# Will this change to a Trainium2 kernel pass its check?

The kernel runs 3 model parts in a row (olmo, olmoed, whisper) on the 8 cores of one Trainium2 chip. It is written with Tile and Bass and kept as a source tree under src/, which a build step joins into one file. The check builds it, runs it in the instruction-level simulator with the race detector on, and compares the outputs with a reference. The source before the change passes.

## The change

~~~diff
--- a/src/common/heads.py
+++ b/src/common/heads.py
@@ -29,8 +29,8 @@
         return y
     def run(self, x, w, names, r=None, before=None):
         self.names = names
-        yield from self.project(x, w, r, before)
-        yield from self.norm_factors(x, w["v"])
+        yield from self.project(x, w, before)
+        yield from self.norm_factors(x, w["v"], r)
         yield from self.weigh()
         heads = []
         for g in range(self.n):
--- a/src/common/layout.py
+++ b/src/common/layout.py
@@ -27,7 +27,7 @@
     ],
 ]
 SMALL = [
-    [("ss_all", 512), ("rows_0", 512), ("rows_1", 512), ("ss", 32), ("factors", 32), ("scales", 32), ("top", 32), ("r", 32), ("factor", 32)],
+    [("ss_all", 512), ("rows_0", 512), ("rows_1", 512), ("ss", 32), ("factors", 32), ("scales", 32), ("top", 32), ("r", 32), ("factor", 32), ("share", 32)],
     [("rows_0", 512), ("top", 32), ("merge_top", 96), ("merge_sum", 96), ("merge_w", 160), ("merge_s", 160), ("merge_r", 96)],
 ]
 GLU = [("clamped", 1024), ("sig", 1024), ("pre", 1024), ("hid", 512), ("hidT_0", 512), ("hidT_1", 512)]
--- a/src/common/queries.py
+++ b/src/common/queries.py
@@ -1,7 +1,6 @@
 from dataclasses import dataclass
 from src.common.consts import ACT, ALU, CORES, F32, P
 from src.common.exchange import ON_ROWS
-from src.common.norms import inverse_root
 from src.common.rope import rotate
 @dataclass
 class HeadsConfig:
@@ -25,18 +24,17 @@
         for j, b in enumerate(blocks):
             self.nc.tensor.transpose(bank[:, j, :], b, self.lane.consts.ident[:])
         return bank
-    def project(self, x, w, r, before):
+    def project(self, x, w, before):
         nc, lane = self.nc, self.lane
         self.ss, self.rot = lane.sb("ss", [P, 2 * self.n], F32), []
         for g in range(self.n):
             yield from before and before(g) or ()
             qk = self.bank(f"qk{g}", [P, 512])
             project(nc, x[g], w["qk"], qk)
-            self.r = r and (yield from r)
             junk = lane.sb("rope_b", [P, 256])
             for i in range(2):
                 out = self.ss[:, 2 * g + i : 2 * g + i + 1]
-                nc.scalar.activation(junk[:], qk[:, 256 * i : 256 * (i + 1)], ACT.Square, scale=1.0 if r is None else self.r, accum_out=out)
+                nc.scalar.activation(junk[:], qk[:, 256 * i : 256 * (i + 1)], ACT.Square, accum_out=out)
             self.rot.append(rotate(lane, qk[:], *self.tables[g](), g))
             yield 4200, 0
     def project_values(self, x, w):
@@ -44,7 +42,7 @@
             v = self.bank(f"v{g}", [P, 256])
             project(self.nc, x[g], w, v)
             self.nc.scalar.activation(self.values[g][:], v[:], ACT.Copy, scale=1.0 if self.r is None else self.r)
-    def norm_factors(self, x, wv):
+    def norm_factors(self, x, wv, r):
         nc, lane, n, c = self.nc, self.lane, self.n, self.lane.consts
         rows = self.bank("row", [2 * n, P])
         nc.tensor.matmul(rows[:], self.ss[:], c.ident32[:], start=True, stop=True)
@@ -53,6 +51,7 @@
         phase, ss = lane.phase, self.names[0]
         phase.gather(ss, mine[:], ON_ROWS)
         lane.close(ss)
+        self.r = r and (yield from r)
         self.project_values(x, wv)
         qT = self.turn("qT", [self.rot[g][:, h, :] for g in range(n) for h in range(2)])
         self.qT = lane.sb("qT", [P, 2 * n, P])
@@ -61,7 +60,12 @@
         total = self.bank("row", [P, 2 * n])
         nc.tensor.matmul(total[:], phase[ss][:], c.pick[2 * n][:], start=True, stop=True)
         f, self.scales = lane.sb("factors", [P, 2 * n], F32), lane.sb("scales", [P, 2, n], F32)
-        inverse_root(lane, f[:], total[:], 2048, self.cfg.eps)
+        share = 1.0 / 2048
+        if self.r is not None:
+            share = lane.sb("share", [P, 1], F32)
+            nc.vector.scalar_tensor_tensor(share[:], self.r, 1.0 / 2048, self.r, op0=ALU.mult, op1=ALU.mult)
+        nc.scalar.activation(f[:], total[:], ACT.Ln, scale=share if self.r is None else share[:], bias=c.eps(self.cfg.eps))
+        nc.scalar.activation(f[:], f[:], ACT.Exp, scale=-0.5)
         if self.r is not None:
             nc.vector.tensor_scalar(f[:], f[:], self.r, None, op0=ALU.mult)
         for g in range(n):
--- a/src/olmoed/stages.py
+++ b/src/olmoed/stages.py
@@ -8,7 +8,10 @@
 def scaled_input(arena, x, gain):
     h = arena.sb("hT_2", [P, 16, P])
     for k in range(16):
-        arena.nc.scalar.mul(h[:, k, :], x[:, k, :], gain[:, k : k + 1])
+        if k % 2:
+            arena.nc.scalar.mul(h[:, k, :], x[:, k, :], gain[:, k : k + 1])
+        else:
+            arena.nc.vector.tensor_scalar(h[:, k, :], x[:, k, :], gain[:, k : k + 1], None, op0=ALU.mult)
     return h
 def input_factor(lane, x):
     nc, c = lane.nc, lane.consts
--- a/src/whisper/block.py
+++ b/src/whisper/block.py
@@ -52,7 +52,7 @@
     def attend(self):
         lane, nc, v = self.lane, self.nc, self.vec
         h = layer_norm(lane, self.x, self.sums, v("g_a"), v("b_a"))
-        yield 300, 2400
+        yield 300, 0
         heads = yield from self_attention(lane, h, self.wt, {"q": v("b_q"), "k": v("b_k")}, self.bias_v, self.q_self, (0, 1, 2, 3, 7))
         y = yield from project_heads(lane, heads, self.wt["o"])
         for k in ("q", "k", "v"):
--- a/src/whisper/selfattn.py
+++ b/src/whisper/selfattn.py
@@ -16,7 +16,7 @@
     for j in range(c.KT):
         nc.tensor.matmul(values[:], x(j), w["v"][j], start=j == 0, stop=j == c.KT - 1)
     nc.vector.tensor_tensor(v[:], values[:], bias_v[:T], op=ALU.add)
-    yield 5000, 500
+    yield 5000, 0
     s = arena.bank(banks[3], [T, c.HEADS, T])
     for j in range(c.HEADS):
         rows = P if j < 4 else 64
@@ -24,10 +24,10 @@
         nc.tensor.matmul(s[:, j, :], q[:rows, j, :], kT[:rows, j // 2, :], start=False, stop=True)
     top, shifted, e = lane.sb("top", [T, c.HEADS], F32), lane0(arena, "shifted", [T, c.HEADS, T], F32), lane0(arena, "weights", [T, c.HEADS, T])
     shifted_exponentials(nc, e[:], shifted[:], s[:], top[:], c.SCALE)
-    yield 700, 1800
+    yield 700, 0
     eT = lane0(arena, "weightsT", [T, c.HEADS, T])
     flip(arena, banks[4], [e[:, j, :] for j in range(c.HEADS)], eT[:], nc.scalar.copy)
-    yield 300, 500
+    yield 300, 0
     sums, mix = arena.bank(banks[0], [P, c.HEADS, T]), arena.bank(banks[1], [P, c.HEADS, T])
     nc.tensor.matmul(sums[:].rearrange("p h t -> p (h t)"), k.ones[:T, :], eT[:].rearrange("p h t -> p (h t)"), start=True, stop=True)
     for j in range(c.HEADS):
~~~

## Review

The diff moves the evaluation of r in src/common/queries.py from project to norm_factors and adds a tile "share". Where does the r generator run in the unchanged file relative to the bank named "row"?

~~~text
$ cat -n src/common/queries.py | sed -n '1,80p'
1	from dataclasses import dataclass
2	from src.common.consts import ACT, ALU, CORES, F32, P
3	from src.common.exchange import ON_ROWS
4	from src.common.norms import inverse_root
5	from src.common.rope import rotate
6	@dataclass
7	class HeadsConfig:
8	    eps: float
9	    scale: float
10	    gap: int
11	    gap_mix: int
12	    banks: dict
13	def project(nc, hT, w, bank):
14	    for k in range(16):
15	        nc.tensor.matmul(bank[:], hT[:, k, :], w[k], start=k == 0, stop=k == 15)
16	    w.done()
17	class Projected:
18	    def __init__(self, lane, cfg, tables, kT, values):
19	        self.lane, self.cfg, self.tables, self.kT, self.values = lane, cfg, tables, kT, values
20	        self.nc, self.n = lane.nc, len(tables)
21	    def bank(self, name, shape, dtype=F32):
22	        return self.lane.arena.bank(self.cfg.banks[name], shape, dtype)
23	    def turn(self, name, blocks):
24	        bank = self.lane.arena.bank(self.cfg.banks[name], [P, len(blocks), P], blocks[0].dtype)
25	        for j, b in enumerate(blocks):
26	            self.nc.tensor.transpose(bank[:, j, :], b, self.lane.consts.ident[:])
27	        return bank
28	    def project(self, x, w, r, before):
29	        nc, lane = self.nc, self.lane
30	        self.ss, self.rot = lane.sb("ss", [P, 2 * self.n], F32), []
31	        for g in range(self.n):
32	            yield from before and before(g) or ()
33	            qk = self.bank(f"qk{g}", [P, 512])
34	            project(nc, x[g], w["qk"], qk)
35	            self.r = r and (yield from r)
36	            junk = lane.sb("rope_b", [P, 256])
37	            for i in range(2):
38	                out = self.ss[:, 2 * g + i : 2 * g + i + 1]
39	                nc.scalar.activation(junk[:], qk[:, 256 * i : 256 * (i + 1)], ACT.Square, scale=1.0 if r is None else self.r, accum_out=out)
40	            self.rot.append(rotate(lane, qk[:], *self.tables[g](), g))
41	            yield 4200, 0
42	    def project_values(self, x, w):
43	        for g in range(self.n):
44	            v = self.bank(f"v{g}", [P, 256])
45	            project(self.nc, x[g], w, v)
46	            self.nc.scalar.activation(self.values[g][:], v[:], ACT.Copy, scale=1.0 if self.r is None else self.r)
47	    def norm_factors(self, x, wv):
48	        nc, lane, n, c = self.nc, self.lane, self.n, self.lane.consts
49	        rows = self.bank("row", [2 * n, P])
50	        nc.tensor.matmul(rows[:], self.ss[:], c.ident32[:], start=True, stop=True)
51	        mine = lane.sb("ss_rows", [2 * n, P], F32)
52	        nc.scalar.copy(mine[:], rows[:])
53	        phase, ss = lane.phase, self.names[0]
54	        phase.gather(ss, mine[:], ON_ROWS)
55	        lane.close(ss)
56	        self.project_values(x, wv)
57	        qT = self.turn("qT", [self.rot[g][:, h, :] for g in range(n) for h in range(2)])
58	        self.qT = lane.sb("qT", [P, 2 * n, P])
59	        nc.vector.tensor_copy(self.qT[:], qT[:])
60	        yield 500, self.cfg.gap
61	        total = self.bank("row", [P, 2 * n])
62	        nc.tensor.matmul(total[:], phase[ss][:], c.pick[2 * n][:], start=True, stop=True)
63	        f, self.scales = lane.sb("factors", [P, 2 * n], F32), lane.sb("scales", [P, 2, n], F32)
64	        inverse_root(lane, f[:], total[:], 2048, self.cfg.eps)
65	        if self.r is not None:
66	            nc.vector.tensor_scalar(f[:], f[:], self.r, None, op0=ALU.mult)
67	        for g in range(n):
68	            k = self.rot[g][:, 2:, :]
69	            nc.vector.tensor_scalar(k, k, f[:, 2 * g + 1 : 2 * g + 2], None, op0=ALU.mult)
70	        for i, s in enumerate((self.cfg.scale, -self.cfg.scale)):
71	            nc.gpsimd.tensor_scalar(self.scales[:, i, :], f[:, 0::2], s, None, op0=ALU.mult)
~~~

Line 35 drove r after the qk matmuls, inside the loop over groups, and lines 49 to 61 use bank "row" twice, so the diff places r between the uses, after the gather. Following scaled_input and input_factor from the diff: what does the r generator issue, which collective or bank does it use, and is ALU imported?

~~~text
$ cat -n src/olmoed/stages.py | sed -n '1,75p'
1	import concourse.bass as bass
2	from src.common.consts import ACT, ALU, CORES, F32, P
3	from src.common.glu import glu
4	from src.common.heads import Heads, parts
5	from src.common.norms import inverse_root, own_part, send_own
6	from src.common.reduce import partials_part, send_partials, sum_received
7	from src.olmoed import config, plan
8	def scaled_input(arena, x, gain):
9	    h = arena.sb("hT_2", [P, 16, P])
10	    for k in range(16):
11	        arena.nc.scalar.mul(h[:, k, :], x[:, k, :], gain[:, k : k + 1])
12	    return h
13	def input_factor(lane, x):
14	    nc, c = lane.nc, lane.consts
15	    total = lane.bank("V", [1, P])
16	    for k in range(0, 16, 4):
17	        sq = lane.sb(("sq_a", "sq_b")[k // 4 % 2], [P, 4, P])
18	        nc.scalar.activation(sq[:], x[:, k : k + 4, :], ACT.Square)
19	        for i in range(4):
20	            nc.tensor.matmul(total[:], c.ones[:, :1], sq[:, i, :], start=k + i == 0, stop=k + i == 15)
21	    row = lane.sb("row_0", [1, P], F32)
22	    nc.scalar.copy(row[:], total[:])
23	    yield 1100, 600
24	    return token_factor(lane, row[:], c.ones32[:1, :1])[:]
25	def token_factor(lane, rows, ones):
26	    column = lane.bank("V", [P, 1])
27	    lane.nc.tensor.matmul(column[:], rows, ones, start=True, stop=True)
28	    r = lane.sb("r", [P, 1], F32)
29	    inverse_root(lane, r[:], column[:], 2048, config.EPS)
30	    return r
31	class Block:
32	    def __init__(self, arena, lane, stream, w, vec):
33	        self.arena, self.lane, self.vec = arena, lane, vec
34	        self.weights, self.blocks = plan.attention_weights(stream, w), []
35	    def ask_experts(self, stream, w, experts):
36	        self.blocks = [*self.blocks, *plan.expert_blocks(stream, w, experts)]
37	    def parts(self):
38	        lane = self.lane
39	        return dict(zip(("ss_2", "mix_2"), parts(lane, ("mix_all_2",)))) | {"h": own_part(lane, "h_all_2", 1)}
40	    def late_parts(self):
41	        return {"sum_2": partials_part(self.arena, "rs_in_2")}
42	    def attend(self, x, table, values, pid):
43	        arena, lane, nc, vec = self.arena, self.lane, self.lane.nc, self.vec
44	        h, kT = scaled_input(arena, x, vec["olmoed_g_a"]), arena.sb("kT_2", [P, 2, P])
45	        heads = Heads(lane, config.HEADS, [lambda: table], kT, values)
46	        (mix,) = yield from heads.run([h], self.weights, ("ss_2", "mix_2"), input_factor(lane, x))
47	        y = heads.out_project(0, mix, self.weights["o"])
48	        self.own = own = arena.sb("own", [P, 2, P], F32)
49	        nc.vector.tensor_tensor(own[:], x[:, bass.ds(pid * 2, 2), :], y[:], op=ALU.add)
50	        h = lane.sb("yg_0", [P, 2, P])
51	        for m in range(2):
52	            nc.vector.tensor_scalar(h[:, m, :], own[:, m, :], vec["olmoed_g_m"][:, m : m + 1], None, op0=ALU.mult)
53	        self.h, self.rows = send_own(lane, "h", h, own[:])
54	        yield 3500, config.GAP_SEND
55	    def experts(self, steps, gates):
56	        lane = self.lane
57	        r = token_factor(lane, self.rows[:], lane.consts.ones32[:CORES, :1])
58	        factor = lane.sb("factor", [P, config.EXPERTS], F32)
59	        lane.nc.vector.tensor_scalar(factor[:], gates[:], r[:], None, op0=ALU.mult)
60	        r = r, r[:]
61	        self.accs = []
62	        h = lane.phase["h"], self.h
63	        yield from glu(steps, h, self.blocks, self.accs, r, lambda u: (factor, factor[:, u // 2 : u // 2 + 1]), gap=config.GAP)
64	    def send(self):
65	        lane = self.lane
66	        self.received = send_partials(lane, "sum_2", self.accs, self.arena.sb("rs_out_2", [P, CORES, 256]))
67	        yield 0, 3500
68	    def settle(self):
69	        y = sum_received(self.lane, self.received)
70	        mine = self.arena.sb("own_out", [P, 2, P])
71	        self.lane.nc.vector.tensor_tensor(mine[:], self.own[:], y[:], op=ALU.add)
72	        return mine
~~~

The diff adds ("share", 32) to the SMALL table of src/common/layout.py. How are the tables turned into offsets, and which bytes does share take?

~~~text
$ cat -n src/common/layout.py | sed -n '1,75p'
1	PAGE = 4096
2	SLOT_BYTES = 8192
3	SLOTS = 16
4	FIXED = [("ident", 256), ("mask", 256), ("ones", 256), ("ones32", 512), ("ident32", 512), ("scalars", 32), ("probe", 32), ("pick_2", 32), ("pick_4", 32)]
5	FIXED += [("vec_1", 128), ("vec_2", 352), ("mem_kT", 4608), ("mem_v", 3840), ("sums_x", 768)]
6	FIXED += [(f"{k}_{i}", 1024) for i in range(3) for k in ("cos_table", "sin_table")]
7	FIXED += [("kT_1", 1024), ("kT_2", 512)] + [(f"values_{i}", 512) for i in range(3)] + [("own", 1024), ("own_out", 512), ("gates", 32)]
8	ROT = [("rot_0", 1024), ("rot_1", 1024), ("qT", 1024)]
9	HEADS = [("pT_0", 512), ("pT_1", 1024), ("mixT_0", 512), ("mixT_1", 512)]
10	TILE = lambda g: [(f"{n}_{g}", 512) for n in ("yg", "sq", "row")]
11	NORM = [("log", 512), ("rbc", 256), ("part0", 1024), ("part1", 1024)]
12	LANES = [
13	    [
14	        ROT + [("rope_a", 1024), ("rope_b", 1024)],
15	        ROT + [("ss_rows", 512)],
16	        ROT + HEADS + [("probs_0", 512), ("probs_1", 1024)],
17	        ROT + HEADS + [("recip_0", 1024), ("recip_1", 1024)],
18	        TILE(0) + TILE(1) + NORM,
19	        [("sq_a", 1024), ("sq_b", 1024)],
20	        [("kT", 576), ("v", 640), ("shifted", 1920), ("weights", 960), ("weightsT", 960), ("inverse", 1920)],
21	        [("cross_0", 1536), ("cross_1", 1536), ("cross_2", 1536), ("crossT_0", 1152), ("crossT_1", 1152), ("partial", 704)],
22	    ],
23	    [
24	        TILE(0) + NORM + [("bias_cv", 640)],
25	        [("heads", 576), ("x", 384), ("squares", 768), ("sums", 768), ("share", 512), ("mean", 384), ("var", 384), ("inv", 384), ("hid_T", 960), ("high", 384), ("low", 384), ("nat", 512)],
26	        [("even", 2560), ("odd", 2560), ("mixed", 1920)],
27	    ],
28	]
29	SMALL = [
30	    [("ss_all", 512), ("rows_0", 512), ("rows_1", 512), ("ss", 32), ("factors", 32), ("scales", 32), ("top", 32), ("r", 32), ("factor", 32)],
31	    [("rows_0", 512), ("top", 32), ("merge_top", 96), ("merge_sum", 96), ("merge_w", 160), ("merge_s", 160), ("merge_r", 96)],
32	]
33	GLU = [("clamped", 1024), ("sig", 1024), ("pre", 1024), ("hid", 512), ("hidT_0", 512), ("hidT_1", 512)]
34	PAGES = [
35	    ["x_nat_0", "mix_all_0", "rs_in_0", "rs_out_2", "nat_2", "rs_out_3"],
36	    ["x_nat_1", "mix_all_1", "y2_all_0", "rs_in_2"],
37	    ["y_all_0", "mix_all_2", "nat_0"],
38	    ["y_all_1", "h_all_2"],
39	    ["rs_in_1", "nat_1"],
40	    ["y2_all_1"],
41	    ["xT_0"],
42	    ["xT_1"],
43	    ["rs_out_0", "hT_2", "rs_out_1", "x4T"],
44	]
45	OVER_PAGES = {
46	    1: [("mix_all_3", 4608), ("x_all_c", 3072), ("x_all_m", 3072), ("partials", 5440), ("sums_c", 768), ("sums_m", 768)],
47	    6: [("bias_v", 640), ("q_self", 960), ("q_cross", 960), ("own_3", 768), ("ln_t", 1920), ("ln_h", 1920), ("vec_rows_2", 256)],
48	    8: [("cos_raw", 384), ("sin_raw", 384), ("gain_rows", 2048), ("vec_rows_1", 256)],
49	}
50	def build_plan():
51	    plan = {}
52	    def put(entries, at, suffix=""):
53	        for name, size in entries:
54	            plan[name + suffix] = (at, size)
55	            at += -(-size // 32) * 32
56	        return at
57	    at = put(FIXED + GLU, 0)
58	    for lane, groups in enumerate(LANES):
59	        at = put(SMALL[lane], at, f".{lane}")
60	        at = max(put(group, at, f".{lane}") for group in groups)
61	    for i, names in enumerate(PAGES):
62	        end = put(OVER_PAGES.get(i, ()), at)
63	        assert end <= at + PAGE * (len(PAGES) - i)
64	        for name in names:
65	            put([(name, PAGE)] if isinstance(name, str) else [(name[0], 2 * PAGE)], at)
66	        at += PAGE
67	    return plan, at
~~~

In layout.py:57-60 the groups of a lane start at one address: sq_a and sq_b (line 19) share the first 2048 bytes with rot_0 and rot_1 (line 8), and share of 32 bytes fits SMALL. stages.py:17-24 writes sq_a, sq_b, row_0, r and bank V; its imports include ALU, in line 2. Where are sb, bank and close defined?

~~~text
$ grep -rnE 'def (sb|bank|close|at|place|release|alloc)\b|build_plan|class (Arena|Lane)|"share"|"sq_a"|"sq_b"|"rot_|rot_\{|def rotate|f"rot' src
src/olmoed/stages.py:17:        sq = lane.sb(("sq_a", "sq_b")[k // 4 % 2], [P, 4, P])
src/whisper/norm.py:23:    share = lane.sb("share", [c.OWNERS, P], F32)
src/whisper/memory.py:15:    def bank(self):
src/common/queries.py:21:    def bank(self, name, shape, dtype=F32):
src/common/arena.py:6:from src.common.layout import SLOT_BYTES, SLOTS, build_plan
src/common/arena.py:9:class Arena:
src/common/arena.py:12:        self.plan, self.ring_at = build_plan()
src/common/arena.py:22:    def sb(self, name, shape, dtype=BF16):
src/common/arena.py:29:    def bank(self, n, shape, dtype=F32, banks=1):
src/common/arena.py:32:    def close(self):
src/common/lane.py:2:class Lane:
src/common/lane.py:7:    def sb(self, name, shape, dtype=BF16):
src/common/lane.py:9:    def bank(self, which, shape, dtype=F32):
src/common/lane.py:14:    def close(self, name):
src/common/rope.py:12:def rotate(lane, x, cos, sin, tile):
src/common/rope.py:14:    a, b, out = (lane.sb(t, shape) for t in ("rope_a", "rope_b", f"rot_{tile}"))
src/common/layout.py:8:ROT = [("rot_0", 1024), ("rot_1", 1024), ("qT", 1024)]
src/common/layout.py:19:        [("sq_a", 1024), ("sq_b", 1024)],
src/common/layout.py:25:        [("heads", 576), ("x", 384), ("squares", 768), ("sums", 768), ("share", 512), ("mean", 384), ("var", 384), ("inv", 384), ("hid_T", 960), ("high", 384), ("low", 384), ("nat", 512)],
src/common/layout.py:50:def build_plan():
src/common/exchange.py:18:    def close(self, name):
src/build.py:181:    def place(name):
~~~

The rotate call in queries.py:40 fills self.rot, read again at queries.py:57 and 68 after the new place of r. Which tile and bytes does rotate return, and which engines write it?

~~~text
$ cat -n src/common/rope.py | sed -n '1,40p'
1	from src.common.consts import ALU, P
2	def tables(arena, i, bank, gains, cos, sin):
3	    nc, shape = arena.nc, [P, 4, 2, 64]
4	    c, s = (arena.sb(f"{k}_table_{i}", shape) for k in ("cos", "sin"))
5	    g = arena.bank(bank, shape)
6	    nc.tensor.matmul(g[:].rearrange("p h a e -> p (h a e)"), arena.consts.ones[:1, :], gains, start=True, stop=True)
7	    nc.vector.tensor_tensor(c[:], g[:], cos.unsqueeze(1).unsqueeze(1).to_broadcast(shape), op=ALU.mult)
8	    for a, sign in enumerate((-1.0, 1.0)):
9	        wide = sin.unsqueeze(1).to_broadcast([P, 4, 64])
10	        nc.vector.scalar_tensor_tensor(s[:, :, a, :], g[:, :, 1 - a, :], sign, wide, op0=ALU.mult, op1=ALU.mult)
11	    return c, s
12	def rotate(lane, x, cos, sin, tile):
13	    nc, shape = lane.nc, [P, 4, 2, 64]
14	    a, b, out = (lane.sb(t, shape) for t in ("rope_a", "rope_b", f"rot_{tile}"))
15	    x = x.rearrange("p (h a e) -> p h a e", h=4, a=2)
16	    nc.vector.tensor_tensor(a[:], x, cos[:], op=ALU.mult)
17	    for i in range(2):
18	        nc.vector.tensor_tensor(b[:, :, i, :], x[:, :, 1 - i, :], sin[:, :, i, :], op=ALU.mult)
19	    nc.vector.tensor_tensor(out[:], a[:], b[:], op=ALU.add)
20	    return out[:].rearrange("p h a e -> p h (a e)")
~~~

rope.py:14-20 shows the tile rot_0 written on the vector engine and returned, 1024 bytes; sq_a lies on the same bytes if both are in one lane. Following the grep to arena.py: does a new tile over a live one simply release the old one?

~~~text
$ cat -n src/common/arena.py | sed -n '1,60p'
1	from contextlib import ExitStack
2	from math import prod
3	import concourse.bass as bass
4	from src.common.consts import BF16, F32, P, Consts
5	from src.common.exchange import Line
6	from src.common.layout import SLOT_BYTES, SLOTS, build_plan
7	BANK_BYTES = 2048
8	SIZES = {BF16: 2, F32: 4}
9	class Arena:
10	    def __init__(self, tc):
11	        self.tc, self.nc = tc, tc.nc
12	        self.plan, self.ring_at = build_plan()
13	        self.stack = ExitStack()
14	        self.sbuf = self.stack.enter_context(tc.tile_pool(name="sbuf", bufs=1))
15	        self.psum = self.stack.enter_context(tc.tile_pool(name="psum", bufs=1, space=bass.MemoryType.PSUM))
16	        self.made, self.line = 0, Line(tc)
17	        self.consts = Consts(self)
18	    def _tile(self, pool, name, shape, dtype, offset):
19	        self.made += 1
20	        name = f"{name.replace('.', '_l')}_{self.made}"
21	        return pool.tile(shape, dtype, name=name, tag=name, offset=offset)
22	    def sb(self, name, shape, dtype=BF16):
23	        at, size = self.plan[name]
24	        assert prod(shape[1:]) * SIZES[dtype] <= size, (name, shape)
25	        return self._tile(self.sbuf, name, shape, dtype, at)
26	    def slot(self, i):
27	        assert i < SLOTS
28	        return self._tile(self.sbuf, f"slot{i}", [P, SLOT_BYTES // 2], BF16, self.ring_at + i * SLOT_BYTES)
29	    def bank(self, n, shape, dtype=F32, banks=1):
30	        assert prod(shape[1:]) * SIZES[dtype] <= banks * BANK_BYTES, shape
31	        return self._tile(self.psum, f"bank{n}", shape, dtype, n * BANK_BYTES)
32	    def close(self):
33	        self.stack.close()
~~~

The grep placed class Lane at lane.py:2 with its own sb, bank and close. Which suffix does Lane.sb add to sq_a, rot_0 and share, and which bank does "V" stand for?

~~~text
$ cat -n src/common/lane.py | sed -n '1,40p'
1	from src.common.consts import BF16, F32
2	class Lane:
3	    def __init__(self, arena, index, banks, stream, limits):
4	        self.arena, self.tc, self.nc, self.consts = arena, arena.tc, arena.nc, arena.consts
5	        self.index, self.banks = index, dict(zip("UV", banks))
6	        self.stream, self.limits = stream, limits
7	    def sb(self, name, shape, dtype=BF16):
8	        return self.arena.sb(f"{name}.{self.index}", shape, dtype)
9	    def bank(self, which, shape, dtype=F32):
10	        return self.arena.bank(self.banks[which], shape, dtype)
11	    @property
12	    def phase(self):
13	        return self.arena.line.phase
14	    def close(self, name):
15	        tile = self.phase[name]
16	        self.phase.close(name)
17	        if name in self.limits:
18	            probe = self.arena.sb("probe", [1, 1], F32)
19	            inst = self.nc.gpsimd.tensor_copy(probe[:], first(tile))
20	            self.stream.allow(*self.limits[name], behind=inst)
21	def first(tile):
22	    ap = tile[:1]
23	    while len(ap.shape) > 2:
24	        ap = ap[:, 0]
25	    return ap[:, :1]
~~~

stages.py:43-46 runs Heads with input_factor on the lane of Block. Which banks do the configurations for qk0, v0, row and qT name?

~~~text
$ grep -rnE 'Lane\(|"qk0"|"V"|HEADS = HeadsConfig|HeadsConfig\(|\.attend\(' src
src/olmoed/stages.py:15:    total = lane.bank("V", [1, P])
src/olmoed/stages.py:26:    column = lane.bank("V", [P, 1])
src/olmoed/config.py:3:BANKS = {"qk0": 6, "v0": 7, "row": 7, "qT": 7, "kT": 7, "pT0": 7, "sums0": 6, "mix0": 7, "y0": 6}
src/olmoed/config.py:4:HEADS = HeadsConfig(eps=EPS, scale=0.088388348, gap=7000, gap_mix=9500, banks=BANKS)
src/whisper/norm.py:11:    total = lane.bank("V", [1, 2, T])
src/whisper/norm.py:25:    total = lane.bank("V", [P, 2, T])
src/schedule.py:39:        lane = lambda i, banks, limits: Lane(arena, i, banks, stream, limits)
src/schedule.py:66:        rest = weave(first.attend(x_nat, weights, [lambda: table(0), lambda: table(1)], values[:2], aside()), memory.fill())
src/schedule.py:77:        finish(weave(block.attend(a.x, made[0], values[2:], pid), side))
src/schedule.py:94:        finish(weave(last.attend(), to_natural(arena, (4, 5), last.input, nat)))
src/common/norms.py:11:    total = lane.bank("V", [1, P])
src/common/norms.py:33:    total = lane.bank("V", [P, P])
src/olmo/config.py:3:BANKS = {"qk0": 0, "qk1": 1, "v0": 2, "v1": 3, "row": 4, "qT": 5, "kT": 4, "pT0": 2, "pT1": 3}
src/olmo/config.py:5:HEADS = HeadsConfig(eps=EPS, scale=0.088388348, gap=3500, gap_mix=9500, banks=BANKS)
~~~

arena.py:18-25 sends each tile to a Tile pool at its planned offset, lane.py:8 adds the lane number, and olmoed/config.py:3 gives qk0 bank 6 and v0, row, qT bank 7. Following schedule.py:39 and 77: which lane does the olmoed Block receive, and what is woven beside it?

~~~text
$ cat -n src/schedule.py | sed -n '36,98p'
36	        pid = nc.vector.partition_id()
37	        x_nat = [olmo.load_x(arena, w1, 0)]
38	        table = load_rope(arena, w1, w2)
39	        lane = lambda i, banks, limits: Lane(arena, i, banks, stream, limits)
40	        weights = olmo_plan.attention_weights(stream, w1)
41	        stream.mark("start")
42	        memory = whisper_memory.Memory(arena, stream, w3, vec)
43	        blocks = olmo_plan.glu_blocks(stream, w1)
44	        block = olmoed.Block(arena, lane(0, olmoed_config.LANE_BANKS, olmoed_config.LIMITS), stream, w2, vec)
45	        block.ask_experts(stream, w2, range(3))
46	        last = whisper.Block(arena, lane(1, whisper_config.BANKS, whisper_config.LIMITS), stream, w3, vec3)
47	        last.ask_first()
48	        block.ask_experts(stream, w2, [3])
49	        last.ask_rest()
50	        stream.allow("start", -2)
51	        x_nat.append(olmo.load_x(arena, w1, 1))
52	        stream.allow("start", -1)
53	        for name, src in (("olmo_g_a2", w1["g_a2"]), ("olmo_g_m2", w1["g_m2"]), ("olmoed_g_a", w2["g_a"]), ("olmoed_g_m", w2["g_m"]), ("whisper_b_ck", w3["b_ck"])):
54	            vec.add(name, src)
55	        gates = arena.sb("gates", [P, olmoed_config.EXPERTS])
56	        vec.load(nc.sync, [(gates, w2["gates"]), (memory.bias, w3["b_cv"].partition_broadcast(P))])
57	        stream.allow(olmo_config.START)
58	        values, made = [arena.sb(f"values_{i}", [P, 256]) for i in range(3)], []
59	        def aside():
60	            vec.flip(5)
61	            made.append(table(2))
62	            yield 300, 0
63	        first = olmo.Layer(arena, lane(0, olmo_config.LANE_BANKS, olmo_config.LIMITS), vec)
64	        line = arena.line
65	        line.open(first.parts())
66	        rest = weave(first.attend(x_nat, weights, [lambda: table(0), lambda: table(1)], values[:2], aside()), memory.fill())
67	        steps = Steps(arena)
68	        a, b = (olmo.TokenTile(first, g, steps) for g in range(2))
69	        def open_next():
70	            line.open(a.parts(lanes[0]) | block.parts() | b.parts(lanes[1]))
71	            yield 300, 0
72	        lanes = [lane(i, olmo_config.SETTLE_BANKS, c) for i, c in enumerate((olmo_config.SETTLE_LIMITS, {}))]
73	        lanes = [lane(i, olmo_config.SETTLE_BANKS, c) for i, c in enumerate((olmo_config.SETTLE_LIMITS, {}))]
74	        feed = a.feed(blocks, olmo_config.GAP_FEED)
75	        finish(weave(feed, chain(first.attend_second(), open_next(), rest or ())))
76	        side = weave(chain(a.send(lanes[0]), a.settle(lanes[0])), b.feed(blocks, 0))
77	        finish(weave(block.attend(a.x, made[0], values[2:], pid), side))
78	        pause = lambda: iter([(olmoed_config.WAIT, 0)])
79	        stores = [olmo.store(arena, t, g, outs[0], (6, 7)) for g, t in enumerate((a, b))]
80	        def open_last():
81	            line.open(block.late_parts() | last.first_parts())
82	            yield 300, 0
83	        side = chain(b.send(lanes[1]), pause(), b.settle(lanes[1]), open_last(), *stores)
84	        finish(weave(block.experts(steps, gates), side))
85	        whisper_plan.add_vectors(vec3, w3, whisper_plan.own_columns(nc.sync))
86	        vec3.load(nc.sync)
87	        last.prepare()
88	        finish(block.send())
89	        vec3.flip(0)
90	        mine = block.settle()
91	        nat = arena.sb("nat_2", [P, 2048])
92	        finish(last.enter(mine))
93	        line.open(last.parts())
94	        finish(weave(last.attend(), to_natural(arena, (4, 5), last.input, nat)))
95	        nc.scalar.dma_start(out=outs[1], in_=nat[:])
96	        finish(chain(last.cross(memory), last.feed(outs[2])))
97	        arena.close()
~~~

arena.py:21 passes an explicit offset and no release. How does Tile define what happens when a new tile is allocated over a live tile that has later readers?

~~~text
$ grep -rnE 'overlap|offset=|[Dd]eadlock|releas.*(tile|slot)|read.*after.*(releas|free)|stale' docs
(library or docs, not printed)
~~~

schedule.py:44 gives the olmoed Block lane 0, so sq_a.0 and rot_0.0 share bytes. The docs grep pointed to docs/trainium-docs/programming-models/02-tile.md:48, where overlapping placed tiles are allowed and Tile adds waits on the first write. What does that page say of reads of the older tile after that write?

~~~text
$ grep -rnE 'Tiles with offsets may overlap|older tile|written over|overwrit|[Dd]eadlock detected|program order|uninitiali|another tensor' docs/trainium-docs/programming-models/02-tile.md
(library or docs, not printed)
~~~

Line 48 makes the first write to sq_a.0 wait for the last use of rot_0.0; lines 62 and 206 show unrunnable orders stopping the compile. The diff makes a later use of rot_0, the key scaling (queries.py:68-69), depend on r through share and f; the transposes at line 57 read rot_0 too, but not f. Does the page count uses issued after the overlapping write, closing the cycle?

~~~text
$ cat -n docs/trainium-docs/programming-models/02-tile.md | sed -n '44,72p'
(library or docs, not printed)
~~~

Page line 48 says, of tiles placed by offset, that the first write to a tile is held back until every tile written before it on the same bytes is used for the last time; line 62 names a deadlock at the compile when a single instruction has its input tile and its output tile on shared bytes; they do not state outright that later-issued uses count. The hazard of sq_a.0 over rot_0.0 is therefore a cycle on lines read, with that one reading likely. What does the check of the changed kernel show?

## Verdict

1. The diff moves the run of input_factor (stages.py:13-24, passed at stages.py:46) from queries.py:35, before rotate at line 40, to after the gather in norm_factors.
2. schedule.py:44 gives this Block lane 0. layout.py:57-60 starts each group of a lane at one address, so sq_a (line 19) and rot_0 (line 8) both take the first 1024 bytes of the lane region, a full overlap. Before, sq_a was written and read before rope.py:19 wrote rot_0.
3. Now rot_0 is written first. stages.py:18 then writes sq_a, while rot_0 is still needed by the transposes (queries.py:57) and the key scaling (queries.py:68-69).
4. By 02-tile.md:48 the first write of sq_a waits for the last use of rot_0. The key scaling needs f, f needs share and r, r needs the row, the row needs the sums of sq_a. That is a cycle. The page does not say outright that later-issued uses count; likely they do, otherwise the result would be a bad read.
5. The entry share has 32 bytes, and its [P, 1] F32 tile takes 4 of them; its lane 1 namesake has another suffix (lane.py:8). ALU is imported at stages.py:2. Summing squares and scaling by r squared over 2048 equals the old sum over 2048.
6. Left open and weighed as small: bank V against banks 6 and 7, whose LANE_BANKS line was not read, and the whisper gap changes, whose files were not read. The cycle in step 4 weighs most.

Forecast: deadlock.

## The check

~~~text
tile_stack_olmo_olmoed_whisper.py: 37 modules, 1441 lines
E   concourse.bass_interp.DeadlockException: Deadlock detected!
E   Tile slot4_278_1800 (needed by I-4046, InstRemoteWaitInc from src/common/stream.py:47) is waiting for a slot of tag 'slot4_278' (without tag= or offset=, a tile's tag is its name) of pool 'sbuf' (bufs=1); live tiles on the bytes of that tag's free slots: slot4_129_759.
E   Tile sq_a_l0_262_1695 (needed by I-1696, InstActivation from src/olmoed/stages.py:21) is waiting for a slot of tag 'sq_a_l0_262' (without tag= or offset=, a tile's tag is its name) of pool 'sbuf' (bufs=1); live tiles on the bytes of that tag's free slots: rot_0_l0_258_1683.
E   If tiles on the same bytes must be live at the same time, give one of them other bytes, for example with offset= or a larger ring window.
Core 0 deadlocked waiting for tile slot slot4_278_1800 (space=SB, bytes=1048576, tag=Some("slot4_278_sbuf_97")) in I-4046
Core 0 deadlocked waiting for tile slot sq_a_l0_262_1695 (space=SB, bytes=131072, tag=Some("sq_a_l0_262_sbuf_97")) in I-1696
(cores stuck: [0]; every core's waits and its program are in check.log)
1 failed
~~~

## Finding the cause

The result confirms that sq_a waits for the bytes of rot_0, and it also names slot4_278, likely a consequence. Before a move of sq_a and sq_b, which banks do LANE_BANKS and SETTLE_BANKS give to V, and who else uses the names row_0, sq_0 or yg_0 on a lane?

~~~text
$ grep -rnE 'BANKS|def eps|row_\{|"row_0"|sq_\{|"sq_|ss_rows|yg_|def weave|def settle|def send\b|LIMITS =' src
src/olmoed/stages.py:20:        sq = lane.sb(("sq_a", "sq_b")[k // 4 % 2], [P, 4, P])
src/olmoed/stages.py:24:    row = lane.sb("row_0", [1, P], F32)
src/olmoed/stages.py:53:        h = lane.sb("yg_0", [P, 2, P])
src/olmoed/stages.py:67:    def send(self):
src/olmoed/stages.py:71:    def settle(self):
src/olmoed/config.py:3:BANKS = {"qk0": 6, "v0": 7, "row": 7, "qT": 7, "kT": 7, "pT0": 7, "sums0": 6, "mix0": 7, "y0": 6}
src/olmoed/config.py:4:HEADS = HeadsConfig(eps=EPS, scale=0.088388348, gap=7000, gap_mix=9500, banks=BANKS)
src/olmoed/config.py:5:LANE_BANKS = (6, 7)
src/olmoed/config.py:8:LIMITS = {}
src/whisper/config.py:5:LIMITS = {"x": ("end", 0)}
src/whisper/config.py:12:BANKS = (6, 7)
src/whisper/config.py:13:MEMORY_BANKS = (6, 7)
src/whisper/memory.py:11:        self.bias, self.banks = arena.sb("bias_cv.1", [P, c.COLS]), c.MEMORY_BANKS
src/whisper/block.py:39:    def send(self, name, x):
src/schedule.py:44:        block = olmoed.Block(arena, lane(0, olmoed_config.LANE_BANKS, olmoed_config.LIMITS), stream, w2, vec)
src/schedule.py:46:        last = whisper.Block(arena, lane(1, whisper_config.BANKS, whisper_config.LIMITS), stream, w3, vec3)
src/schedule.py:63:        first = olmo.Layer(arena, lane(0, olmo_config.LANE_BANKS, olmo_config.LIMITS), vec)
src/schedule.py:72:        lanes = [lane(i, olmo_config.SETTLE_BANKS, c) for i, c in enumerate((olmo_config.SETTLE_LIMITS, {}))]
src/schedule.py:73:        lanes = [lane(i, olmo_config.SETTLE_BANKS, c) for i, c in enumerate((olmo_config.SETTLE_LIMITS, {}))]
src/common/queries.py:49:        mine = lane.sb("ss_rows", [2 * n, P], F32)
src/common/order.py:1:def weave(main, side=None):
src/common/consts.py:33:    def eps(self, value, rows=P):
src/common/layout.py:15:        ROT + [("ss_rows", 512)],
src/common/layout.py:19:        [("sq_a", 1024), ("sq_b", 1024)],
src/common/norms.py:9:    sq = lane.sb(f"sq_{tile}", [P, 2, P])
src/common/norms.py:14:    row = lane.sb(f"row_{tile}", [1, P], F32)
src/common/norms.py:27:    yg = lane.sb(f"yg_{tile}", [P, 2, P])
src/olmo/stages.py:23:        turn = lambda g: to_channels(arena, config.TURN_BANKS, nats[g], self.x[g])
src/olmo/stages.py:47:    def send(self, lane):
src/olmo/stages.py:50:    def settle(self, lane):
src/olmo/config.py:3:BANKS = {"qk0": 0, "qk1": 1, "v0": 2, "v1": 3, "row": 4, "qT": 5, "kT": 4, "pT0": 2, "pT1": 3}
src/olmo/config.py:4:BANKS |= {"sums0": 4, "mix0": 5, "sums1": 0, "mix1": 1, "y0": 4, "y1": 5}
src/olmo/config.py:5:HEADS = HeadsConfig(eps=EPS, scale=0.088388348, gap=3500, gap_mix=9500, banks=BANKS)
src/olmo/config.py:6:LANE_BANKS = (3, 2)
src/olmo/config.py:7:SETTLE_BANKS = (6, 7)
src/olmo/config.py:8:TURN_BANKS = (4, 5)
src/olmo/config.py:13:LIMITS = {"y_0": ("experts", 0)}
src/olmo/config.py:14:SETTLE_LIMITS = {}
~~~

The message names slot4_278 at src/common/stream.py:47 beside sq_a. How does the stream hand out ring slots?

~~~text
$ cat -n src/common/stream.py | sed -n '1,75p'
1	from collections import deque
2	from concourse import mybir
3	from src.common.layout import SLOT_BYTES, SLOTS
4	SLOT = SLOT_BYTES // 2
5	ROW = 512
6	class Weights:
7	    def __init__(self, stream, uses):
8	        self.stream, self.views, self.slots, self.uses = stream, [], [], uses
9	    def __getitem__(self, k):
10	        while k >= len(self.views):
11	            self.stream.start()
12	        return self.views[k]
13	    def tiles(self, k, count):
14	        self[k + count - 1]
15	        return list({id(s): s for s in self.slots[k : k + count]}.values())
16	    def done(self):
17	        self.uses -= 1
18	        self.stream.pump()
19	class Stream:
20	    def __init__(self, arena):
21	        self.arena, self.nc, self.tc = arena, arena.nc, arena.tc
22	        self.next, self.owner = 0, [None] * SLOTS
23	        self.queue, self.gate, self.started, self.limit, self.marks = deque(), None, 0, 0, {}
24	        self.loaded = [self.tc.alloc_semaphore(f"loaded{i}") for i in range(SLOTS)]
25	    def free(self):
26	        owner = self.owner[self.next % SLOTS]
27	        return owner is None or owner.uses <= 0
28	    def pump(self):
29	        while self.queue and self.started < self.limit and self.free():
30	            self.start()
31	    def start(self):
32	        self.started += 1
33	        self.queue.popleft()()
34	    def mark(self, name):
35	        self.marks[name] = self.started + len(self.queue)
36	    def allow(self, mark, more=0, behind=None):
37	        self.limit, self.gate = max(self.limit, self.marks[mark] + more), behind
38	        self.pump()
39	    def take(self, weights):
40	        i = self.next % SLOTS
41	        self.next += 1
42	        assert self.owner[i] is None or self.owner[i].uses <= 0, f"slot {i} is taken before its last reader (load {self.next}, {self.owner[i].uses} uses left)"
43	        self.owner[i] = weights
44	        return i, self.arena.slot(i)
45	    def load(self, weights, pieces):
46	        i, slot = self.take(weights)
47	        with self.tc.tile_critical(name=f"load{self.next}", done={(self.loaded[i], 16 * len(pieces)): [slot[:]]}) as section:
48	            for view, src in pieces:
49	                self.nc.sync.dma_start(out=view(slot), in_=src).then_inc(self.loaded[i], 16)
50	        if self.gate is not None:
51	            info = mybir.DependencyInfo(mybir.DependencyClass.Sync, mybir.DependencyReason.DATA)
52	            self.tc.add_manual_dep(section, self.gate.ins.name, info, reason="the stream pauses for an exchange")
53	            self.gate = None
54	        return slot
55	    def scratch(self, shape):
56	        out = Weights(self, 1)
57	        view = lambda t: t[:, : shape[1] * shape[2]].rearrange("p (a b) -> p a b", a=shape[1])
58	        self.queue.append(lambda: out.views.append(view(self.take(out)[1])))
59	        return out
60	    def k_tiles(self, ws, cols=None, first=0, count=None, uses=1, width=None):
61	        ws = ws if isinstance(ws, list) else [ws]
62	        count = count or ws[0].shape[0] // 128
63	        cols = cols or slice(0, width or ws[0].shape[1])
64	        width = cols.stop - cols.start
65	        total = width * len(ws)
66	        out, per_slot = Weights(self, uses), SLOT // total
67	        def start(j, n):
68	            pieces = []
69	            for i, w in enumerate(ws):
70	                for c in range(0, width, ROW if width > 2 * ROW else width):
71	                    e = min(c + ROW, width) if width > 2 * ROW else width
72	                    src = w[first + 128 * j : first + 128 * (j + n), cols.start + c : cols.start + e].rearrange("(j p) c -> p j c", p=128)
73	                    view = lambda t, a=i * width + c, b=i * width + e: t[:, : n * total].rearrange("p (j c) -> p j c", j=n)[:, :, a:b]
74	                    pieces.append((view, src))
75	            slot = self.load(out, pieces)
~~~

The build output names two waiting tiles and points to its log. Which instructions does check.log list behind slot4_129_759?

~~~text
$ grep -rnE 'rot_0_l0_258|slot4_129_759|slot4_278|waiting for a slot' check.log
8431:Core 0 deadlocked waiting for tile slot slot4_278_1800 (space=SB, bytes=1048576, tag=Some("slot4_278_sbuf_97")) in instruction I-4046
8618:I-762:  SP DMACopy out=[sym_ap(slot4_129_759)] in=[sym_ap(olmo_w_down)] queue=qSPDynamicHW mode=Copy oob_is_err=True cce_op=AluOpType.bypass single_packet=False ant_dge_precooked=True  update:S[loaded4]+=16 layer=timed_kernel
8619:I-763:  SP DMACopy no_sync_deps=[I-762] out=[sym_ap(slot4_129_759)] in=[sym_ap(olmo_w_down)] queue=qSPDynamicHW mode=Copy oob_is_err=True cce_op=AluOpType.bypass single_packet=False ant_dge_precooked=True  update:S[loaded4]+=16 layer=timed_kernel
8620:I-764:  SP DMACopy no_sync_deps=[I-763] out=[sym_ap(slot4_129_759)] in=[sym_ap(olmo_w_down)] queue=qSPDynamicHW mode=Copy oob_is_err=True cce_op=AluOpType.bypass single_packet=False ant_dge_precooked=True  update:S[loaded4]+=16 layer=timed_kernel
8621:I-765:  SP DMACopy no_sync_deps=[I-764] out=[sym_ap(slot4_129_759)] in=[sym_ap(olmo_w_down)] queue=qSPDynamicHW mode=Copy oob_is_err=True cce_op=AluOpType.bypass single_packet=False ant_dge_precooked=True  update:S[loaded4]+=16 layer=timed_kernel
8892:I-1242:  PE Matmult out=[sym_ap(bank0_181_1095)] in=[sym_ap(slot4_129_759), sym_ap(hidT_0_195_1191)] start_tensor_calc=False stop_tensor_calc=False tile_size=(128, 128) tile_position=(0, 0)  layer=timed_kernel
8893:I-1243:  PE Matmult no_sync_deps=[I-1242] out=[sym_ap(bank1_182_1096)] in=[sym_ap(slot4_129_759), sym_ap(hidT_0_195_1191)] start_tensor_calc=False stop_tensor_calc=False tile_size=(128, 128) tile_position=(0, 0)  layer=timed_kernel
8894:I-1244:  PE Matmult no_sync_deps=[I-1243] out=[sym_ap(bank2_183_1097)] in=[sym_ap(slot4_129_759), sym_ap(hidT_0_195_1191)] start_tensor_calc=False stop_tensor_calc=False tile_size=(128, 128) tile_position=(0, 0)  layer=timed_kernel
8895:I-1245:  PE Matmult no_sync_deps=[I-1244] out=[sym_ap(bank3_184_1098)] in=[sym_ap(slot4_129_759), sym_ap(hidT_0_195_1191)] start_tensor_calc=False stop_tensor_calc=False tile_size=(128, 128) tile_position=(0, 0)  layer=timed_kernel
8896:I-1246:  PE Matmult no_sync_deps=[I-1245] out=[sym_ap(bank0_181_1095)] in=[sym_ap(slot4_129_759), sym_ap(hidT_0_195_1191)] start_tensor_calc=False stop_tensor_calc=False tile_size=(128, 128) tile_position=(0, 0)  layer=timed_kernel
8897:I-1247:  PE Matmult no_sync_deps=[I-1246] out=[sym_ap(bank1_182_1096)] in=[sym_ap(slot4_129_759), sym_ap(hidT_0_195_1191)] start_tensor_calc=False stop_tensor_calc=False tile_size=(128, 128) tile_position=(0, 0)  layer=timed_kernel
8898:I-1248:  PE Matmult no_sync_deps=[I-1247] out=[sym_ap(bank2_183_1097)] in=[sym_ap(slot4_129_759), sym_ap(hidT_0_195_1191)] start_tensor_calc=False stop_tensor_calc=False tile_size=(128, 128) tile_position=(0, 0)  layer=timed_kernel
[cut]
~~~

The older slot4 is used by I-1755, issued after the blocked I-1696, so slot4_278 is likely a consequence; V is bank 7 and is copied out at stages.py:25 before its yield. Where does weave place side work at that yield, so that lane 0 tiles could meet moved sq tiles?

~~~text
$ cat -n src/common/order.py | sed -n '1,40p'
1	def weave(main, side=None):
2	    budget = 0
3	    for _, gap in main:
4	        budget += gap
5	        while side is not None and budget > 0:
6	            step = next(side, None)
7	            if step is None:
8	                side = None
9	            else:
10	                budget -= max(step[0], 150)
11	    return side
12	def finish(side):
13	    for _ in side or ():
14	        pass
15	def chain(*stages):
16	    for stage in stages:
17	        yield from stage
~~~

norms.py:9-27 allocates sq_0, row_0 and yg_0 on a lane, and schedule.py:76 gives lane 0 to a.send and a.settle. Which yields in olmo/stages.py separate the lane 0 tiles of token tile a from those of block.attend?

~~~text
$ cat -n src/olmo/stages.py | sed -n '18,85p'
18	        lane = self.lane
19	        heads = parts(lane, ("mix_all_0", "mix_all_1"))
20	        return dict(zip(("ss", "mix_0", "mix_1"), heads)) | {f"y_{g}": own_part(lane, f"y_all_{g}", g) for g in range(2)}
21	    def attend(self, nats, w, tables, values, aside):
22	        arena, lane, gain = self.arena, self.lane, "olmo_g_a2"
23	        turn = lambda g: to_channels(arena, config.TURN_BANKS, nats[g], self.x[g])
24	        yield from turn(0)
25	        heads = Heads(lane, config.HEADS, tables, arena.sb("kT_1", [P, 2, 2 * P]), values)
26	        mixes = yield from heads.run(self.x, w, ("ss", "mix_0", "mix_1"), before=lambda g: g and chain(turn(1), aside))
27	        sent = []
28	        for g in range(2):
29	            sent.append(send_scaled(lane, f"y_{g}", heads.out_project(g, mixes[g], w["o"]), self.vec[gain], g))
30	            yield 3500, config.GAP_OUT * g
31	        self.second = sent[1]
32	        add_normed(lane, *sent[0], config.EPS, self.x[0])
33	        yield 300, 0
34	    def attend_second(self):
35	        add_normed(self.lane, *self.second, config.EPS, self.x[1])
36	        yield 300, 0
37	class TokenTile:
38	    def __init__(self, layer, g, steps):
39	        self.arena, self.g, self.vec, self.steps = layer.arena, g, layer.vec, steps
40	        self.x = layer.x[g]
41	    def feed(self, blocks, gap):
42	        self.accs = []
43	        yield from glu(self.steps, (self.x, self.x), [lambda b=b: b for b in blocks], self.accs, gap=gap)
44	    def parts(self, lane):
45	        g = self.g
46	        return {f"sum_{g}": partials_part(self.arena, f"rs_in_{g}"), f"y2_{g}": own_part(lane, f"y2_all_{g}", 0)}
47	    def send(self, lane):
48	        self.received = send_partials(lane, f"sum_{self.g}", self.accs, self.arena.sb(f"rs_out_{self.g}", [P, CORES, 256]))
49	        yield 0, config.GAP_SEND
50	    def settle(self, lane):
51	        sent = send_scaled(lane, f"y2_{self.g}", sum_received(lane, self.received), self.vec["olmo_g_m2"])
52	        yield 1800, config.GAP_SETTLE
53	        add_normed(lane, *sent, config.EPS, self.x)
54	        yield 300, 1000
55	def store(arena, tile, g, out, banks):
56	    nat = arena.sb(f"nat_{g}", [P, 2048])
57	    yield from to_natural(arena, banks, tile.x, nat)
58	    arena.nc.scalar.dma_start(out=out[g * P : (g + 1) * P, :], in_=nat[:])
59	    yield 0, 0
~~~

order.py:1-11 shows the side driven only at yields; schedule.py:76 runs a.send and a.settle to their end as the main work of an earlier weave call, before block.attend starts; the gaps only set how much of b.feed runs beside them. Moving sq_a and sq_b behind rot_0 keeps r late. Does the changed layout pass the build, the run and the comparison?

The message names sq_a_l0_262, first written by I-1696 from stages.py (input_factor), waiting for rot_0_l0_258. In layout.py line 8 puts rot_0 and line 19 puts sq_a at the start of the same lane 0 region, 1024 bytes each. The change in queries.py moved the run of r from before rotate to after the gather in norm_factors, so rot_0 is written before sq_a. The transposes for qT and the scaling of the keys still use rot_0 afterwards, and the latter needs f, which needs share, r, row_0 and the sums of sq_a. Nothing can release rot_0. The second tile, slot4_278, waits for slot4_129, one of whose users, I-1755, was issued after I-1696, so it is likely a consequence.

~~~diff
--- a/src/common/layout.py
+++ b/src/common/layout.py
@@ -16,7 +16,7 @@
         ROT + HEADS + [("probs_0", 512), ("probs_1", 1024)],
         ROT + HEADS + [("recip_0", 1024), ("recip_1", 1024)],
         TILE(0) + TILE(1) + NORM,
-        [("sq_a", 1024), ("sq_b", 1024)],
+        ROT[:1] + [("sq_a", 1024), ("sq_b", 1024)],
         [("kT", 576), ("v", 640), ("shifted", 1920), ("weights", 960), ("weightsT", 960), ("inverse", 1920)],
         [("cross_0", 1536), ("cross_1", 1536), ("cross_2", 1536), ("crossT_0", 1152), ("crossT_1", 1152), ("partial", 704)],
     ],
~~~

The check should pass: sq_a and sq_b then take bytes 1024 to 3072 of the lane region, beside rot_0 and below ss_rows at 3072. rot_1 is not made for the single group of olmoed, row_0 follows sq_a, and qT is made after r.

~~~text
tile_stack_olmo_olmoed_whisper.py: 37 modules, 1441 lines
Relative error of output 0 in the simulator: 5.906e-03
Relative error of output 1 in the simulator: 6.335e-03
Relative error of output 2 in the simulator: 7.384e-03
1 passed
~~~

## Why

In src/common/layout.py, sq_a and rot_0 both began at the start of the lane 0 region. The change to src/common/queries.py issued input_factor after rotate had written rot_0. The first write of sq_a then waited for the last use of rot_0, while the key scaling, a later use of rot_0, needed f, hence share, r and the sums taken from sq_a: a cycle. The build stopped, naming sq_a_l0_262 and the live rot_0_l0_258. With sq_a and sq_b placed behind rot_0 and r still late, the check passed; slot4_278 needed no patch of its own.

For these two tiles of the olmoed block, shared bytes held while sq_a was used up before rot_0 was written, shared bytes failed once a later use of rot_0 depended on sq_a, and separate bytes held in that late order.

Read before the verdict: src/common/queries.py:1-80, src/olmoed/stages.py:1-75, src/common/layout.py:1-75, src/common/rope.py:1-40, src/common/arena.py:1-60, src/common/lane.py:1-40, src/schedule.py:36-98, docs/trainium-docs/programming-models/02-tile.md:44-72.
